# Will this change to a Trainium2 kernel pass its check?

The kernel runs 3 model parts in a row (sdxl, openelm, qwen317) on the 8 cores of one Trainium2 chip. It is written with Tile and Bass and kept as a source tree under src/, which a build step joins into one file. The check builds it, runs it in the instruction-level simulator with the race detector on, and compares the outputs with a reference. The source before the change passes.

## The change

~~~diff
--- a/src/openelm/ffn.py
+++ b/src/openelm/ffn.py
@@ -27,7 +27,7 @@
     t = k.t
     with section(k, "openelm_ffn") as s:
         s.act.eng.preload_act_table(Act.Silu)
-        warm(s, 10, "e_ffn")
+        warm(s, 16, "e_ffn")
         clear(s, t["y1R"])
         own(s, t["y0R"], t["y0"])
         s.finished(s.pool, t["y0R"], t["y0"])
--- a/src/qwen317/ffn.py
+++ b/src/qwen317/ffn.py
@@ -65,7 +65,7 @@
         s.early(s.act, reads=("vecs1",), writes=("q_hT", "q_sil"))
         s.early(s.dve, reads=("vecs1",), writes=("q_hT", "q_hn"))
         s.seal(s.act, s.dve)
-        warm(s, 18, "q_ffn")
+        warm(s, 9, "q_ffn")
         down(s, *up(s, gains(s)))
         s.finished(s.pe, t["q_hT"], t["q_wg"], t["q_wu"], t["q_hn"], t["q_hid"], t["q_wdn"], t["ident"])
         s.finished(s.act, t["q_hR"], t["q_hT"], t["vecs1"], t["q_sil"], t["epsc"], *k.pair)
--- a/src/schedule.py
+++ b/src/schedule.py
@@ -12,13 +12,6 @@
     for table in (s_plan.BANKS, e_plan.BANKS, q_plan.BANKS):
         k.t.plan_banks(table)
     return Stream(k, s_loads.loads(k) | e_loads.loads(k) | q_loads.loads(k))
-def probe(k, name, out):
-    if name:
-        with section(k, "probe_" + name) as s:
-            s.pool.did(s.pool.eng.keepalive_nop([s.pool.eng.lower_ap(k.t[name][:])]))
-            s.finished(s.pool, name)
-    with k.tc.collective(replica_groups=[list(range(8))], shared_outs=[k.t[out][:]], sems=0, stream=f"probe{name}") as cc:
-        cc.wait_entry_barrier(synchronizes=[])
 def run(k):
     stream = plan(k)
     with k.tc.manual_schedule():
@@ -31,9 +24,6 @@
         qkv.exchange(k)
         setup.load(k)
         attn.run(k)
-        probe(k, "s_wckv", "q_xn")
-        probe(k, "s_wcq", "q_xn")
-        probe(k, None, "mixS")
         attn.exchange(k)
         stream.go("wco", "gate", "up", hold=["opR", "ckR", "cvR"])
         rows.run(k)
--- a/src/sdxl/ffn.py
+++ b/src/sdxl/ffn.py
@@ -35,7 +35,7 @@
     t = k.t
     with section(k, "sdxl_ffn") as s:
         s.act.eng.preload_act_table(Act.Gelu_apprx_tanh)
-        warm(s, 20, "ffn")
+        warm(s, 30, "ffn")
         clear(s, t["y0R"])
         make_orders(s)
         tables.make(s)
--- a/src/sdxl/plan.py
+++ b/src/sdxl/plan.py
@@ -4,8 +4,8 @@
     "qkv": [("spare", (6,), ()), ("k", (4, 5), ()), ("v", (7, 0), ()), ("q", (1, 2), ()), ("last", (3,), ()), ("mem", (4, 5), ("k",))],
     "attn": [("scores", (0, 1), ()), ("turned", (2, 3), ()), ("mixed", (4, 5, 4), ()), ("spare", (7,), ()), ("product", (6,), ()),
              ("out0", (0, 1, 7), ("scores", "spare")), ("out1", (3, 5, 6), ("turned", "mixed", "product"))],
-    "rows": [("sums", (0, 1), ()), ("spread", (2, 3, 4, 5, 6, 7, 2, 3), ()), ("vectors", (4,), ("spread",)), ("small", (2,), ("spread",)),
-             ("turned", (3, 2), ("spread", "small")), ("spare", (6,), ("spread",))],
+    "rows": [("sums", (0, 1), ()), ("spread", (2, 3, 4, 5), ()), ("vectors", (7,), ()), ("small", (2,), ("spread",)),
+             ("turned", (3, 2), ("spread", "small")), ("spare", (6,), ())],
     "cross": [("keys_turned", (7, 6), ()), ("queries", (4, 5), ()), ("queries_turned", (6, 7), ("keys_turned",)), ("scores", (0, 1, 2), ()),
               ("turned", (0, 1, 2), ("scores",)), ("spare", (3,), ()), ("mixed", (6, 7, 6), ("queries_turned",)), ("next", (4, 5), ("queries",))],
     "ffn": [("spare", (7,), ()), ("ring", tuple(range(8)), ("spare",))],
--- a/src/sdxl/rows.py
+++ b/src/sdxl/rows.py
@@ -13,13 +13,15 @@
 def spread(s):
     t, put = s.k.t, []
     for i in range(4):
-        pair, lane = t.pair_of("rows", "spread", i), (s.dve, s.act)[i % 2]
-        if i == 3:
-            s.pe.wait(*put[0])
+        pair, lane = t.pair_of("rows", "spread", i % 2), (s.dve, s.act)[i % 2]
+        if i == 2:
+            warm(s, 3, "rows")
+        if i > 1:
+            s.pe.wait(*put[i - 2])
         n = add_row(s, pair, t["rows6"][:, 2 + i, :], alone=True)
         put.append((lane, lane.take(s.pe, n, halves(t["norm4"][:, i, :]), pair[:, :, 0:320])))
-    s.pe.wait(*put[1])
     copied = turn_vectors(s, 1, t.bank("rows", "vectors"))()
+    warm(s, 4, "rows")
     s.pe.wait(*put[2])
     s.pe.wait(*put[3])
     return copied
@@ -39,7 +41,6 @@
         sums = t.pair_of("rows", "sums")
         start_from(s, sums, t["xr"], t["ident"], t["rows6"][:, 0, :])
         copied = spread(s)
-        warm(s, 8, "rows")
         n = add_partial(s, sums)
         n, kept = norm(s, sums, n, 0, t["c_xn"], t["h2T"])
         cross.turn_keys(s, copied)
~~~

## Review

The diff rewrites spread in src/sdxl/rows.py, halves the spread banks in src/sdxl/plan.py, and drops probe from src/schedule.py. This read of src/sdxl/rows.py asks which engine orders each bank's reuse in spread, and where warm and the callers stand around it.

~~~text
$ cat -n src/sdxl/rows.py | sed -n '1,70p'
1	from src.common.consts import turn_vectors
2	from src.common.fold import add_row, halves, layer_norm, project, start_from, turn
3	from src.common.order import section
4	from src.common.warm import warm
5	from src.sdxl import cross
6	from src.sdxl.config import EPS, KT
7	def keep(s, pair):
8	    return s.dve.did(s.dve.eng.tensor_copy(halves(s.k.t["resid"][:]), pair[:, :, 0:320]))
9	def norm(s, sums, n, i, xn, out):
10	    t = s.k.t
11	    n = layer_norm(s, sums, n, t["norm4"][:, 2 * i, :], t["norm4"][:, 2 * i + 1, :], t["xg"], xn, t["stl"], t.bank("rows", "small"), "rows", EPS)
12	    return turn(s, xn, [(s.dve, m) for m in n], out, t.banks("rows", "turned")), keep(s, sums)
13	def spread(s):
14	    t, put = s.k.t, []
15	    for i in range(4):
16	        pair, lane = t.pair_of("rows", "spread", i), (s.dve, s.act)[i % 2]
17	        if i == 3:
18	            s.pe.wait(*put[0])
19	        n = add_row(s, pair, t["rows6"][:, 2 + i, :], alone=True)
20	        put.append((lane, lane.take(s.pe, n, halves(t["norm4"][:, i, :]), pair[:, :, 0:320])))
21	    s.pe.wait(*put[1])
22	    copied = turn_vectors(s, 1, t.bank("rows", "vectors"))()
23	    s.pe.wait(*put[2])
24	    s.pe.wait(*put[3])
25	    return copied
26	def add_partial(s, pair):
27	    t, counts = s.k.t, []
28	    for b in range(2):
29	        for g in range(4):
30	            for h in range(2):
31	                for c in range(2):
32	                    lanes = slice(64 * c + 32 * h, 64 * c + 32 * h + 32)
33	                    inst = s.pe.eng.matmul(pair[lanes, b, 0:320], t["permS"][0:64, 64 * c:64 * c + 32], t["opR"][:, 2 * g + h, 320 * b:320 * b + 320], start=False, stop=g == 3)
34	        counts.append(s.pe.did(inst))
35	    return counts
36	def run(k):
37	    t = k.t
38	    with section(k, "rows") as s:
39	        sums = t.pair_of("rows", "sums")
40	        start_from(s, sums, t["xr"], t["ident"], t["rows6"][:, 0, :])
41	        copied = spread(s)
42	        warm(s, 8, "rows")
43	        n = add_partial(s, sums)
44	        n, kept = norm(s, sums, n, 0, t["c_xn"], t["h2T"])
45	        cross.turn_keys(s, copied)
46	        q = cross.queries(s, n)
47	        sums = t.pair_of("cross", "next")
48	        mixed = cross.attend(s, q, kept)
49	        for (a, b), ready in mixed:
50	            s.pe.wait(*ready)
51	            n = project(s, sums, lambda i: t["cmT"][:, i, :], lambda i: t["s_wco"][:, i, :], range(a, b), first=False, last=b == KT)
52	        n, kept = norm(s, sums, n, 1, t["f_xn"], t["h3S"])
53	        for lane, m in zip((s.act, s.dve), n):
54	            s.ready(lane, m, t["h3S"])
55	        s.finished(s.pe, "opR", "permS", "xr", "rows6", "lanes2", "resid", "identf", "ident", "pair2", "h2T", "s_wco", "ckR", "cq", "cqT", "ckT",
56	                   "cvR", "cP", "cPT", "cmT", "c_xn", "f_xn", "stl", "vstage1", *k.pair)
57	        s.seal(s.act)
58	        s.finished(s.act, "cq", "stl", "epsc", "stc", "cP", "cPT", "cmT", "ckT", "h2T", "cqT", "norm4", *k.pair)
59	        s.finished(s.dve, "resid", "norm4", "xg", "vecs1", "h2T", "cq", "cqT", "ckT", "stc", "stl", "cP", "cPT", "cmT",
60	                   "c_xn", "f_xn", *k.pair)
~~~

The diff adds pe waits on put[i - 2] that guard bank reuse; vectors now takes bank 7, spare keeps bank 6, and the separate put[1] wait after the loop is gone. Where are turn_vectors, turn_keys and probe defined and used, and where are warm, pair_of, plan_banks and add_row defined across src?

~~~text
$ grep -rnE 'turn_vectors|turn_keys|def warm|def pair_of|def plan_banks|def add_row|probe|def start_from|def banks?\b|keepalive|def layer_norm|def take|def wait\b|def finished' src
src/sdxl/cross_kv.py:23:    def take(self):
src/sdxl/cross.py:7:def turn_keys(s, free):
src/sdxl/rows.py:1:from src.common.consts import turn_vectors
src/sdxl/rows.py:22:    copied = turn_vectors(s, 1, t.bank("rows", "vectors"))()
src/sdxl/rows.py:45:        cross.turn_keys(s, copied)
src/sdxl/ln1.py:2:from src.common.consts import turn_vectors, vec
src/sdxl/ln1.py:41:    copy = turn_vectors(s, 0, t.bank("ln1", "vectors"))
src/schedule.py:15:def probe(k, name, out):
src/schedule.py:17:        with section(k, "probe_" + name) as s:
src/schedule.py:18:            s.pool.did(s.pool.eng.keepalive_nop([s.pool.eng.lower_ap(k.t[name][:])]))
src/schedule.py:20:    with k.tc.collective(replica_groups=[list(range(8))], shared_outs=[k.t[out][:]], sems=0, stream=f"probe{name}") as cc:
src/schedule.py:34:        probe(k, "s_wckv", "q_xn")
src/schedule.py:35:        probe(k, "s_wcq", "q_xn")
src/schedule.py:36:        probe(k, None, "mixS")
src/common/warm.py:1:def warm(s, n, stage):
src/common/arena.py:11:    def plan_banks(self, table):
src/common/arena.py:19:    def banks(self, stage, use):
src/common/arena.py:21:    def bank(self, stage, use, i=0):
src/common/arena.py:23:    def pair_of(self, stage, use, i=0):
src/common/banks.py:5:    def take(self):
src/common/stream.py:26:                k.sp.keepalive_nop([k.sp.lower_ap(k.t[name][:])])
src/common/order.py:13:    def wait(self, lane, n=None):
src/common/order.py:24:    def take(self, pe, n, out, src, scale=None):
src/common/order.py:35:    def finished(self, lane, *tensors):
src/common/order.py:38:        for nop, tensors in ((lane.eng.keepalive_nop, reads), (lane.eng.clobber_nop, writes)):
src/common/consts.py:66:def turn_vectors(s, group, bank):
src/common/fold.py:6:def start_from(s, pair, resid, ident, bias):
src/common/fold.py:10:def add_row(s, pair, row, alone=False):
src/common/fold.py:26:def layer_norm(s, pair, n, gain, bias, xg, xn, st, small, stage, eps):
~~~

The grep places turn_vectors at src/common/consts.py:66, turn_keys at src/sdxl/cross.py:7, and plan_banks at src/common/arena.py:11. Which instructions does turn_vectors put on pe into its bank, which lane copies them out, and what does copied carry?

~~~text
$ cat -n src/common/consts.py | sed -n '30,86p'
30	def make(s):
31	    t, dve = s.k.t, s.dve
32	    s.k.eps = {}
33	    for i, e in enumerate((1e-5, 1e-6)):
34	        s.k.eps[e] = t["epsc"][:, i:i + 1]
35	        dve.did(dve.eng.memset(s.k.eps[e], e))
36	    dve.did(dve.eng.tensor_copy(t["ident"][:, :], t["identf"][:, :]))
37	    s.finished(dve, "identf", "ident", "epsc")
38	def make_pairs(s):
39	    t, pool = s.k.t, s.pool
40	    identf, pair2, pair4, lanes = t["identf"], t["pair2"], t["pair4"], t["lanes2"]
41	    n = pool.did(pool.eng.memset(lanes[:], 1.0))
42	    for sign, base in ((1, 0), (-1, 63)):
43	        pool.wait(pool, n)
44	        n = pool.did(pool.eng.affine_select(out=lanes[:], in_=lanes[:], pattern=[[sign, 128]], compare_op=Alu.is_ge, fill=0.0, base=base, channel_multiplier=-64 * sign))
45	    pool.did(pool.eng.tensor_copy(t["permS"][:, :].rearrange("p (c m t) -> p c m t", c=2, m=4), identf[:, :].rearrange("p (m c t) -> p c m t", m=4, c=2)))
46	    do = lambda inst: pool.wait(pool, pool.did(inst))
47	    do(pool.eng.tensor_tensor(out=pair2[:, 0:64], in0=identf[:, 0:64], in1=identf[:, 64:128], op=Alu.add))
48	    do(pool.eng.tensor_tensor(out=pair4[:, 0:32], in0=pair2[:, 0:32], in1=pair2[:, 32:64], op=Alu.add))
49	    do(pool.eng.tensor_scalar(out=pair2[:, 0:64], in0=pair2[:, 0:64], scalar1=0.5, scalar2=None, op0=Alu.mult))
50	    pool.did(pool.eng.tensor_copy(pair2[:, 64:128], pair2[:, 0:64]))
51	    for q in range(1, 4):
52	        pool.did(pool.eng.tensor_copy(pair4[:, 32 * q:32 * q + 32], pair4[:, 0:32]))
53	    s.finished(pool, identf, pair2, pair4, lanes, t["permS"])
54	def make_orders(s):
55	    t, pool = s.k.t, s.pool
56	    identf = t["identf"]
57	    pool.did(pool.eng.tensor_copy(t["permE"][:, :].rearrange("p (q m t) -> p q m t", q=4, m=2), identf[:, :].rearrange("p (m q t) -> p q m t", m=2, q=4)))
58	    pool.did(pool.eng.tensor_copy(t["pickQ"][:, :].rearrange("p (q t) -> p q t", q=4), identf[:, :].rearrange("p (q e) -> p q e", q=4)[:, :, 0:16]))
59	    s.finished(pool, identf, t["permE"], t["pickQ"])
60	def small_loads(k, group):
61	    out, stage = [], k.t[f"vstage{group}"]
62	    for name, (a, _) in places(group).items():
63	        _, rows, width, _ = VECTORS[name]
64	        out.append((stage, stage[0:rows, a:a + width], k.ins[name].rearrange("(r n) -> r n", r=rows)))
65	    return out
66	def turn_vectors(s, group, bank):
67	    t, ps, last = s.k.t, bank.bitcast(BF16), 0
68	    for name, (a, b) in places(group).items():
69	        _, rows, width, tiles = VECTORS[name]
70	        for i in range(tiles):
71	            col = b + rows * i
72	            inst = s.pe.eng.transpose(ps[:, 8 * last:8 * last + rows], t[f"vstage{group}"][0:rows, a + i:a + width:tiles], t["ident"][0:rows, 0:rows])
73	            last += 1
74	    m = s.pe.did(inst)
75	    def copy():
76	        s.dve.wait(s.pe, m)
77	        n, last = 0, 0
78	        for name, (a, b) in places(group).items():
79	            _, rows, width, tiles = VECTORS[name]
80	            src = ps[:, 8 * last:8 * (last + tiles)].rearrange("p (i n) -> p i n", n=8)[:, :, 0:rows]
81	            n = s.dve.did(s.dve.eng.tensor_copy(t[f"vecs{group}"][:, b:b + rows * tiles].rearrange("p (i n) -> p i n", n=rows), src))
82	            last += tiles
83	        return n
84	    return copy
85	def vec(k, name, i=0, n=1):
86	    group = VECTORS[name][0]
~~~

The same grep places plan_banks at src/common/arena.py:11 and pair_of at line 23. How does plan_banks check the third field of each entry, and is pair_of counted in pairs of the tuple, so that indices 0 and 1 cover banks 2 to 5?

~~~text
$ cat -n src/common/arena.py | sed -n '1,60p'
1	from concourse import mybir
2	F32, BF16 = mybir.dt.float32, mybir.dt.bfloat16
3	SLAB = 212480
4	SIZE = {F32: 4, BF16: 2}
5	class Arena:
6	    def __init__(self, nc, steps):
7	        self.nc, self.steps, self.regions, self.at, self.uses = nc, steps, [], {}, {}
8	        slab = nc.alloc_sbuf_tensor("arena", [128, SLAB // 4], F32)
9	        self.base = nc.lookup_mloc(slab).addr
10	        self.pair = [nc.alloc_psum_tensor(f"pair{i}", [128, 2, 512], F32) for i in range(4)]
11	    def plan_banks(self, table):
12	        for stage, uses in table.items():
13	            holder = {}
14	            for use, banks, leaving in uses:
15	                for q in banks:
16	                    assert holder.get(q, use) in (use, *leaving), f"{stage}: {use} takes bank {q} of {holder[q]}"
17	                    holder[q] = use
18	            self.uses[stage] = {use: banks for use, banks, _ in uses}
19	    def banks(self, stage, use):
20	        return [self.pair[q // 2][:, q % 2, :] for q in self.uses[stage][use]]
21	    def bank(self, stage, use, i=0):
22	        return self.banks(stage, use)[i]
23	    def pair_of(self, stage, use, i=0):
24	        a, b = self.uses[stage][use][2 * i:2 * i + 2]
25	        assert a % 2 == 0 and b == a + 1
26	        return self.pair[a // 2]
27	    def place(self, name, offset, shape, dtype, first, last):
28	        size = SIZE[dtype]
29	        for n in shape[1:]:
30	            size *= n
31	        a, b = self.steps.index(first), self.steps.index(last)
32	        assert a <= b and name not in self.at, f"{name}: {first} comes after {last}, or a name used twice"
33	        assert offset % 32 == 0 and offset + size <= SLAB, f"{name}: [{offset}, {offset + size}) does not fit"
34	        for other, lo, hi, c, d in self.regions:
35	            clash = offset < hi and lo < offset + size and a <= d and c <= b
36	            assert not clash, f"{name} and {other} share bytes while both are live"
37	        self.regions.append((name, offset, offset + size, a, b))
38	        self.at[name] = self.nc.alloc_sbuf_tensor_at(name, list(shape), dtype, offset=self.base + offset)
39	    def place_all(self, table):
40	        for row in table:
41	            self.place(*row)
42	    def __getitem__(self, name):
43	        return self.at[name]
~~~

Both questions are answered: turn_vectors transposes into its bank on pe and copies out on dve, returning that dve count, and arena.py:24 slices pairs, so indices 0 and 1 are banks 2-3 and 4-5. Does turn_keys, whose keys_turned uses banks 7 and 6 in the diff's table, wait on copied before it writes bank 7?

~~~text
$ cat -n src/sdxl/cross.py | sed -n '1,60p'
1	from src.common.arena import BF16
2	from src.common.fold import halves, project, start_from, turn as turn_rows
3	from src.common.softmax import divide, exponentials, minus_max
4	from src.common.warm import warm
5	from src.sdxl.config import KT, SCALE
6	GROUPS = ((0, 4), (4, 4), (8, 2))
7	def turn_keys(s, free):
8	    t, pe, act = s.k.t, s.pe, s.act
9	    pe.wait(s.dve, free)
10	    ck = t["ckR"][:].rearrange("p r f -> p (r f)")
11	    for a, n, bank in ((0, 8, 0), (8, 2, 1)):
12	        view = t.bank("cross", "keys_turned", bank).bitcast(BF16).rearrange("p (k n) -> p k n", k=8)
13	        for i in range(n):
14	            inst = pe.eng.transpose(view[:, i, :], ck[:, 128 * (a + i):128 * (a + i) + 128], t["ident"][:, :])
15	        n_ = pe.did(inst)
16	        act.take(pe, n_, t["ckT"][:, a:a + n, :], view[:, 0:n, :])
17	def queries(s, n):
18	    t, pe, act, dve = s.k.t, s.pe, s.act, s.dve
19	    p = t.pair_of("cross", "queries")
20	    pe.wait(act, n[0])
21	    pe.wait(dve, n[1])
22	    n = project(s, p, lambda i: t["h2T"][:, i, :], lambda i: t["s_wcq"][:, i, :], range(KT))
23	    s.ready(pe, n[1], t["s_wcq"])
24	    cq = halves(t["cq"][:])
25	    act.take(pe, n[0], cq[:, 0, :], p[:, 0, 0:320], SCALE)
26	    d = dve, dve.take(pe, n[1], cq[:, 1, :], p[:, 1, 0:320], SCALE)
27	    pe.wait(act)
28	    return turn_rows(s, t["cq"], (d, d), t["cqT"], t.banks("cross", "queries_turned"))
29	def attend(s, q, kept):
30	    k, t, pe, act, dve = s.k, s.k.t, s.pe, s.act, s.dve
31	    st = t["stc"]
32	    nmax, tot, inv = st[:, 0:10], st[:, 10:20], st[:, 20:30]
33	    banks, turned_in = t.banks("cross", "scores"), t.banks("cross", "turned")
34	    cv = t["cvR"][:].rearrange("p r f -> p (r f)")
35	    scored, exps = [], []
36	    def softmax(g):
37	        b0, n = GROUPS[g]
38	        ps, m = scored[g]
39	        cols = slice(b0, b0 + n)
40	        m = minus_max(s, m, ps[:, 0:n, :], nmax[:, cols])
41	        exps.append(exponentials(s, m, [ps[:, b, :] for b in range(n)], [t["cP"][:, b, :] for b in range(b0, b0 + n)], nmax[:, cols], tot[:, cols]))
42	    def normalize(g):
43	        b0, n = GROUPS[g]
44	        cols = slice(b0, b0 + n)
45	        return divide(s, exps[g], [t["cP"][:, b, :] for b in range(b0, b0 + n)], tot[:, cols], inv[:, cols])
46	    def turn(g, n, lane):
47	        pe.wait(dve, n)
48	        b0, n = GROUPS[g]
49	        pt = turned_in[g].bitcast(BF16).rearrange("p (b n) -> p b n", b=8)
50	        for b in range(n):
51	            inst = pe.eng.transpose(pt[:, b, :], t["cP"][:, b0 + b, :], t["ident"][:, :])
52	        return lane, lane.take(pe, pe.did(inst), t["cPT"][:, b0:b0 + n, :], pt[:, 0:n, :])
53	    def mix(g, put, lane):
54	        b0, n = GROUPS[g]
55	        pe.wait(*put)
56	        mp = t.bank("cross", "mixed", g).rearrange("p (b n) -> p b n", b=8)
57	        for b in range(n):
58	            for p in range(2):
59	                i = b0 + b
60	                inst = pe.eng.matmul(mp[64 * p:64 * p + 64, b, :], cv[:, 128 * i + 64 * p:128 * i + 64 * p + 64], t["cPT"][:, i, 64 * p:64 * p + 64], start=True, stop=True)
~~~

The grep placed start_from, add_row and layer_norm in src/common/fold.py. Does add_row with alone=True write a whole fresh row and return a count for each half, and on which waits do small and turned take banks 2 and 3?

~~~text
$ cat -n src/common/fold.py | sed -n '1,75p'
1	from src.common.arena import BF16
2	from src.common.kernel import Act, Alu
3	from src.common.warm import warm
4	def halves(ap):
5	    return ap.rearrange("p (a n) -> p a n", a=2)
6	def start_from(s, pair, resid, ident, bias):
7	    for b in range(2):
8	        s.pe.eng.matmul(pair[:, b, 0:320], ident[:, :], resid[:, 320 * b:320 * b + 320], start=True, stop=False)
9	    add_row(s, pair, bias)
10	def add_row(s, pair, row, alone=False):
11	    for b in range(2):
12	        inst = s.pe.eng.matmul(pair[:, b, 0:320], s.k.t["lanes2"][:, :], row[:, 320 * b:320 * b + 320], start=alone, stop=alone)
13	    return s.pe.did(inst)
14	def project(s, pair, lhs, w, steps, first=True, last=True):
15	    pe, counts = s.pe, []
16	    for b in range(2):
17	        for i in steps:
18	            for c in range(2):
19	                col = 640 * c + 320 * b
20	                inst = pe.eng.matmul(pair[64 * c:64 * c + 64, b, 0:320], lhs(i), w(i)[:, col:col + 320],
21	                                     start=first and i == steps[0], stop=last and i == steps[-1])
22	        if last:
23	            counts.append(pe.did(inst))
24	    return counts
25	PIECES = ((0, 3), (3, 5))
26	def layer_norm(s, pair, n, gain, bias, xg, xn, st, small, stage, eps):
27	    k, pe, act, dve = s.k, s.pe, s.act, s.dve
28	    bn, mom, tot = st[:, 0:12].rearrange("p (a b) -> p a b", b=6), st[:, 12:14], st[:, 14:18]
29	    warm(s, 5, stage)
30	    for b in range(2):
31	        dve.wait(pe, n[b])
32	        m = dve.did(dve.eng.bn_stats(out=bn[:, b, :], in_=pair[:, b, 0:320]))
33	    dve.wait(dve, m)
34	    dve.wait(dve, dve.did(dve.eng.bn_aggr(out=mom, in_=bn)))
35	    m = dve.did(dve.eng.scalar_tensor_tensor(out=mom[:, 1:2], in0=mom[:, 0:1], scalar=mom[:, 0:1], in1=mom[:, 1:2], op0=Alu.mult, op1=Alu.add))
36	    pe.wait(dve, m)
37	    m = pe.did(pe.eng.matmul(small[:, 0:2], k.t["pair2"][:, :], mom, start=True, stop=True))
38	    warm(s, 6, stage)
39	    dve.wait(pe, m)
40	    dve.wait(dve, dve.did(dve.eng.tensor_copy(tot[:, 0:2], small[:, 0:2])))
41	    m = dve.did(dve.eng.scalar_tensor_tensor(out=tot[:, 2:3], in0=tot[:, 0:1], scalar=tot[:, 0:1], in1=tot[:, 1:2], op0=Alu.mult, op1=Alu.subtract))
42	    act.wait(dve, m)
43	    r = tot[:, 3:4]
44	    act.wait(act, act.did(act.eng.activation(r, tot[:, 2:3], Act.Ln, scale=-1.0, bias=k.eps[eps])))
45	    a = act.did(act.eng.activation(r, r, Act.Exp, scale=-0.5))
46	    dve.wait(dve, dve.did(dve.eng.scalar_tensor_tensor(out=halves(xg[:]), in0=pair[:, :, 0:320], scalar=tot[:, 0:1], in1=halves(gain), op0=Alu.subtract, op1=Alu.mult)))
47	    dve.wait(act, a)
48	    pieces = [slice(128 * a, 128 * b) for a, b in PIECES]
49	    return [dve.did(dve.eng.scalar_tensor_tensor(out=xn[:, c], in0=xg[:, c], scalar=r, in1=bias[:, c], op0=Alu.mult, op1=Alu.add)) for c in pieces]
50	def turn(s, xn, ready, out, banks):
51	    pe, done = s.pe, []
52	    for (a, b), bank, n, lane in zip(PIECES, banks, ready, (s.act, s.dve)):
53	        ps = bank.bitcast(BF16)[:, 0:128 * (b - a)].rearrange("p (j n) -> p j n", j=b - a)
54	        pe.wait(*n)
55	        for j in range(a, b):
56	            inst = pe.eng.transpose(ps[:, j - a, :], xn[:, 128 * j:128 * j + 128], s.k.t["ident"][:, :])
57	        done.append(lane.take(pe, pe.did(inst), out[:].rearrange("p (c j) n -> p j c n", c=2)[:, a:b], ps.rearrange("p j (c n) -> p j c n", c=2)))
58	    return done
~~~

Bank 7 is answered: cross.py:9 makes pe wait for dve count copied ahead of its transposes, and fold.py:13 gives add_row one pe count for both halves. Bank 2 is reused at fold.py:37. Do take, wait and finished in src/common/order.py, from the grep, order reuse by counts?

~~~text
$ cat -n src/common/order.py | sed -n '1,75p'
1	from contextlib import contextmanager
2	from concourse import mybir
3	class Lane:
4	    def __init__(self, name, eng, sem):
5	        self.name, self.eng, self.sem = name, eng, sem
6	        self.start()
7	    def start(self):
8	        self.n, self.seen = 0, {}
9	    def did(self, inst):
10	        inst.then_inc(self.sem, 1)
11	        self.n += 1
12	        return self.n
13	    def wait(self, lane, n=None):
14	        n = lane.n if n is None else n
15	        if self.seen.get(lane.name, 0) < n:
16	            self.eng.wait_ge(lane.sem, n)
17	            self.seen[lane.name] = n
18	    def copy(self, out, src, scale=None):
19	        if self.name == "act":
20	            return self.did(self.eng.copy(out, src) if scale is None else self.eng.activation(out, src, mybir.ActivationFunctionType.Copy, scale=scale))
21	        if scale is None:
22	            return self.did(self.eng.tensor_copy(out, src))
23	        return self.did(self.eng.tensor_scalar(out=out, in0=src, scalar1=scale, scalar2=None, op0=mybir.AluOpType.mult))
24	    def take(self, pe, n, out, src, scale=None):
25	        self.wait(pe, n)
26	        return self.copy(out, src, scale)
27	class Section:
28	    def __init__(self, k, done):
29	        self.k, self.done, self.last, self.sealed = k, done, [], []
30	        self.pe, self.act, self.dve, self.pool = (k.lanes[n] for n in ("pe", "act", "dve", "pool"))
31	        for lane in k.lanes.values():
32	            lane.start()
33	    def ready(self, lane, n, *tensors):
34	        self.done.setdefault((lane.sem, n), []).extend(t[:] for t in tensors)
35	    def finished(self, lane, *tensors):
36	        self.last.append((lane, [self.k.t[t] if isinstance(t, str) else t for t in tensors]))
37	    def early(self, lane, reads=(), writes=()):
38	        for nop, tensors in ((lane.eng.keepalive_nop, reads), (lane.eng.clobber_nop, writes)):
39	            if tensors:
40	                nop([lane.eng.lower_ap((self.k.t[t] if isinstance(t, str) else t)[:]) for t in tensors])
41	    def seal(self, *lanes):
42	        self.sealed += lanes
43	    def close(self):
44	        for lane in self.sealed:
45	            mark = self.k.t["seal_" + lane.name]
46	            lane.did(lane.eng.copy(mark[:], self.k.t["epsc"][0:1, 0:1]) if lane.name == "act" else lane.eng.memset(mark[:], 0.0))
47	            self.finished(lane, mark)
48	        for lane, tensors in self.last:
49	            self.ready(lane, lane.n, *tensors)
50	@contextmanager
51	def section(k, name):
52	    done = {}
53	    with k.tc.tile_critical(name=name, done=done):
54	        s = Section(k, done)
55	        yield s
56	        s.close()
~~~

take waits on pe's count, wait makes its own engine wait on the named lane's semaphore, and section passes name and done to tile_critical; how that orders entry against attn was not shown here. The removed probe is the remaining large change. In src/schedule.py, which steps stand around the three probes, and which tiles and stream loads do the steps after them hold?

~~~text
$ cat -n src/schedule.py | sed -n '1,65p'
1	from src.common import consts, setup
2	from src.common.order import section
3	from src.common.stream import Stream
4	from src.openelm import attn as e_attn, ffn as e_ffn, hand_over, loads as e_loads, plan as e_plan, qkv as e_qkv, tables
5	from src.qwen317 import ffn as q_ffn, intake as q_intake, loads as q_loads, plan as q_plan
6	from src.sdxl import attn, ffn, loads as s_loads, plan as s_plan, qkv, rows
7	STEPS = ["setup", "s_self", "s_ckv", "s_mix", "s_oproj", "s_cq", "s_rows", "s_ag", "s_ffn", "s_rs", "e_in", "e_kv", "e_attn", "e_ag", "e_ffn", "e_rs",
8	         "q_in", "q_ag", "q_ffn", "q_rs", "q_sum", "end"]
9	def plan(k):
10	    for table in (consts.REGIONS, s_plan.REGIONS, e_plan.REGIONS, q_plan.REGIONS):
11	        k.t.place_all(table)
12	    for table in (s_plan.BANKS, e_plan.BANKS, q_plan.BANKS):
13	        k.t.plan_banks(table)
14	    return Stream(k, s_loads.loads(k) | e_loads.loads(k) | q_loads.loads(k))
15	def probe(k, name, out):
16	    if name:
17	        with section(k, "probe_" + name) as s:
18	            s.pool.did(s.pool.eng.keepalive_nop([s.pool.eng.lower_ap(k.t[name][:])]))
19	            s.finished(s.pool, name)
20	    with k.tc.collective(replica_groups=[list(range(8))], shared_outs=[k.t[out][:]], sems=0, stream=f"probe{name}") as cc:
21	        cc.wait_entry_barrier(synchronizes=[])
22	def run(k):
23	    stream = plan(k)
24	    with k.tc.manual_schedule():
25	        stream.go("x", "qkv")
26	        stream.go("ckv", "wo", "wcq")
27	        setup.load_first(k)
28	        with section(k, "constants") as s:
29	            consts.make(s)
30	        qkv.run(k)
31	        qkv.exchange(k)
32	        setup.load(k)
33	        attn.run(k)
34	        probe(k, "s_wckv", "q_xn")
35	        probe(k, "s_wcq", "q_xn")
36	        probe(k, None, "mixS")
37	        attn.exchange(k)
38	        stream.go("wco", "gate", "up", hold=["opR", "ckR", "cvR"])
39	        rows.run(k)
40	        ffn.gather(k)
41	        setup.burst(k, "small_tables", k.pool, tables.small_loads(k))
42	        stream.go("down", "e_qkv", "e_wo", hold=["h3Ra", "h3Rb"])
43	        ffn.run(k)
44	        ffn.exchange(k)
45	        hand_over.finish(k)
46	        stream.go("e_up", hold=["rsR"])
47	        with e_qkv.exchange(k):
48	            hand_over.run(k)
49	        stream.go("q_gate0", "q_gate1", hold=["kvR"])
50	        e_attn.run(k)
51	        e_ffn.gather(k)
52	        stream.go("e_down", "q_up0", "q_up1", hold=["e_hRa", "e_hRb"])
53	        with e_ffn.exchange(k):
54	            e_ffn.run(k)
55	        stream.go("q_down0", hold=["e_rsR"])
56	        q_intake.run(k)
57	        q_ffn.gather(k)
58	        q_intake.own_out(k)
59	        q_intake.send_out(k)
60	        stream.go("q_down1", hold=["q_hR"])
61	        hand_over.store_out(k)
62	        q_intake.store_out(k)
63	        q_ffn.run(k)
64	        q_ffn.exchange(k)
65	        q_ffn.finish(k)
~~~

The schedule lines show the steps around the probes, whose collectives name q_xn and mixS and whose tiles are s_wckv and s_wcq. Where across src are these four tiles placed, loaded, read and exchanged, and which collectives and barriers exist?

~~~text
$ grep -rnE 'tc\.collective|entry_barrier|synchronizes|"mixS"|"s_wckv"|"s_wcq"|"q_xn"|eng\..*"spare"|"spare"' src
src/sdxl/cross_kv.py:19:            inst = s.pe.eng.matmul(self.ps.rearrange("p (a n) -> p a n", a=2), t["memT"][:, kk, :], t["s_wckv"][:, :, kk, :], start=kk == 0, stop=kk == KT_MEM - 1)
src/sdxl/cross.py:22:    n = project(s, p, lambda i: t["h2T"][:, i, :], lambda i: t["s_wcq"][:, i, :], range(KT))
src/sdxl/cross.py:23:    s.ready(pe, n[1], t["s_wcq"])
src/sdxl/attn.py:67:        self.mixes[i] = s.act.take(s.pe, self.mixed, order(t["mixS"][0:m, i, :], "m r t"), order(mp[0:m, :], "r m t"))
src/sdxl/attn.py:75:                inst = s.pe.eng.matmul(ps[:, 0:width], t["mixS"][0:rows, i, 128 * m:128 * m + 128], t["s_wo"][0:rows, i, a:a + width], start=i == 0, stop=i == 2)
src/sdxl/attn.py:112:        s.finished(s.pe, "qT", "kTo", "kTr", "qT2", "kTo2", "kTr2", "vo", "vr", "P", "PT", "ident", "mixS", "s_wo", "memT", "s_wckv")
src/sdxl/attn.py:114:        s.finished(s.act, "P", "PT", "mixS", "st2", "epsc", *k.pair)
src/sdxl/plan.py:3:    "ln1": [("turned", (0, 1, 2), ()), ("vectors", (7,), ()), ("spare", (6,), ())],
src/sdxl/plan.py:4:    "qkv": [("spare", (6,), ()), ("k", (4, 5), ()), ("v", (7, 0), ()), ("q", (1, 2), ()), ("last", (3,), ()), ("mem", (4, 5), ("k",))],
src/sdxl/plan.py:5:    "attn": [("scores", (0, 1), ()), ("turned", (2, 3), ()), ("mixed", (4, 5, 4), ()), ("spare", (7,), ()), ("product", (6,), ()),
src/sdxl/plan.py:6:             ("out0", (0, 1, 7), ("scores", "spare")), ("out1", (3, 5, 6), ("turned", "mixed", "product"))],
src/sdxl/plan.py:8:             ("turned", (3, 2), ("spread", "small")), ("spare", (6,), ("spread",))],
src/sdxl/plan.py:10:              ("turned", (0, 1, 2), ("scores",)), ("spare", (3,), ()), ("mixed", (6, 7, 6), ("queries_turned",)), ("next", (4, 5), ("queries",))],
src/sdxl/plan.py:11:    "ffn": [("spare", (7,), ()), ("ring", tuple(range(8)), ("spare",))],
src/sdxl/plan.py:12:    "sum": [("sums", (6, 7), ()), ("spare", (4,), ())],
src/sdxl/plan.py:18:    ("s_wckv", 19200, [128, 2, 16, 160], BF16, "setup", "s_self"),
src/sdxl/plan.py:21:    ("s_wcq", 60160, [128, 10, 1280], BF16, "setup", "s_cq"),
src/sdxl/plan.py:51:    ("mixS", 52480, [128, 3, 256], BF16, "s_self", "s_self"),
src/sdxl/loads.py:13:    out["ckv"] += [(t["s_wckv"], t["s_wckv"][:, i].rearrange("p (g j) n -> p g j n", j=RUN), runs(ins[n], KT_MEM // RUN, RUN))
src/qwen317/intake.py:18:        v, m, _ = rms_turn(s, ps, n, t["q_xn"], t["ste"], t.bank("q_intake", "small"), t.bank("q_intake", "turned"), EPS)
src/qwen317/intake.py:25:        s.finished(pe, *(t[x] for x in ("e_rsR", "identf", "ident", "permE", "pair4", "resid", "y1", "q_xn", "ste")), *k.pair[0:3])
src/qwen317/intake.py:26:        s.finished(s.act, *(t[x] for x in ("q_xn", "ste", "epsc")), *k.pair[0:3])
src/qwen317/intake.py:27:        s.finished(dve, *(t[x] for x in ("q_xn", "ste", "resid")), *k.pair[0:3])
src/qwen317/plan.py:4:    "q_ffn": [("gated", (0, 1, 2, 3), ()), ("turned", (4, 5), ()), ("spare", (7,), ()), ("down", (6, 7, 0, 1), ("gated", "spare"))],
src/qwen317/plan.py:5:    "q_sum": [("sums", (2, 3), ()), ("spare", (4,), ())],
src/qwen317/plan.py:15:    ("q_xn", 177152, [128, 512], BF16, "q_in", "q_in"),
src/schedule.py:20:    with k.tc.collective(replica_groups=[list(range(8))], shared_outs=[k.t[out][:]], sems=0, stream=f"probe{name}") as cc:
src/schedule.py:21:        cc.wait_entry_barrier(synchronizes=[])
src/schedule.py:34:        probe(k, "s_wckv", "q_xn")
src/schedule.py:35:        probe(k, "s_wcq", "q_xn")
src/schedule.py:36:        probe(k, None, "mixS")
src/common/warm.py:4:    bank = s.k.t.bank(stage, "spare")
src/common/outputs.py:10:    with k.tc.collective(replica_groups=ALL, shared_outs=[dst[:] for dst, _ in pairs], sems=len(pairs), stream=name) as cc:
src/common/outputs.py:16:                cc.wait_entry_barrier(synchronizes=[])
src/common/exchange.py:10:    with k.tc.collective(replica_groups=ALL, shared_outs=acquire, sems=1) as cc:
src/common/exchange.py:13:    with k.tc.collective(replica_groups=ALL, shared_outs=[ap for _, acquire in groups for ap in acquire], sems=len(groups)) as cc:
src/common/exchange.py:18:    with k.tc.collective(replica_groups=ALL, shared_outs=acquire, sems=1) as cc:
src/common/exchange.py:23:        with k.tc.collective(replica_groups=ALL, shared_outs=[dst for dst, _ in pairs], sems=len(pairs)) as cc:
src/common/exchange.py:38:    with k.tc.collective(replica_groups=ALL, shared_outs=[dst[:] for dst, _ in pairs], sems=len(pairs), stream=name) as cc:
src/openelm/plan.py:3:    "e_intake": [("picked", (0,), ()), ("small", (1,), ()), ("turned", (2,), ()), ("spare", (7,), ())],
(43 lines in all)
~~~

The schedule lines put the probes between attn.run and attn.exchange, and the grep, which printed 40 of 43 lines, puts the collectives in src/schedule.py, src/common/exchange.py and outputs.py. Hazards open: warm's bank 6, entry against attn's pairs, and peers' writes without the probe barriers. What do the collectives in src/common/exchange.py acquire and wait for before they write to peers?

~~~text
$ cat -n src/common/exchange.py | sed -n '1,60p'
1	from contextlib import contextmanager
2	from src.common.peers import arms, route
3	ALL = [list(range(8))]
4	def issue(cc, recv, sends, acquire, block=False):
5	    inc = 0
6	    for dst, src, kind, pattern, sizes in sends:
7	        inc += cc.remote_dma_broadcast_einops(dst, src, remote_sem=recv, sizes=sizes or None, **{kind: pattern})
8	    cc.wait_inc(recv, inc, acquire=acquire, block_collective=block)
9	def send(k, sends, acquire, block=False):
10	    with k.tc.collective(replica_groups=ALL, shared_outs=acquire, sems=1) as cc:
11	        issue(cc, *cc.sems, sends, acquire, block)
12	def send_groups(k, groups):
13	    with k.tc.collective(replica_groups=ALL, shared_outs=[ap for _, acquire in groups for ap in acquire], sems=len(groups)) as cc:
14	        for recv, (sends, acquire) in zip(cc.sems, groups):
15	            issue(cc, recv, sends, acquire)
16	@contextmanager
17	def around(k, sends, acquire):
18	    with k.tc.collective(replica_groups=ALL, shared_outs=acquire, sems=1) as cc:
19	        yield
20	        issue(cc, *cc.sems, sends, acquire)
21	def all_gather(k, pairs, block=False, apart=False):
22	    if apart:
23	        with k.tc.collective(replica_groups=ALL, shared_outs=[dst for dst, _ in pairs], sems=len(pairs)) as cc:
24	            counts = [cc.remote_dma_broadcast_einops(dst, src, remote_sem=recv, repeat="R p f -> S p R f") for recv, (dst, src) in zip(cc.sems, pairs)]
25	            for recv, count, (dst, _) in zip(cc.sems, counts, pairs):
26	                cc.wait_inc(recv, count, acquire=[dst], block_collective=True)
27	        return
28	    send(k, [(dst, src, "repeat", "R p f -> S p R f", {}) for dst, src in pairs], [dst for dst, _ in pairs], block)
29	def sums_to_owners(dst, tiles, parts):
30	    rows = 16 * parts
31	    return [(dst[rows * m:rows * m + rows].rearrange_multi_partition("(c t) r f -> c t r f", c=parts), src[:], "rearrange",
32	             "R (S t) (c f) -> S c t R f", dict(c=parts)) for m, src in enumerate(tiles)]
33	def scatter_sums(k, dst, tiles, parts):
34	    send(k, sums_to_owners(dst, tiles, parts), [dst[:]])
35	def scatter_around(k, dst, tiles, parts):
36	    return around(k, sums_to_owners(dst, tiles, parts), [dst[:]])
37	def to_sibling(k, name, pairs):
38	    with k.tc.collective(replica_groups=ALL, shared_outs=[dst[:] for dst, _ in pairs], sems=len(pairs), stream=name) as cc:
39	        for rank, arm in arms(k):
40	            keywords, engines = route(arm, rank, rank ^ 1)
41	            for recv, (dst, src) in zip(cc.sems, pairs):
42	                cc.remote_dma(dst[:], src[:], remote_sem=recv, **keywords)
43	            for recv, (dst, _) in zip(cc.sems, pairs):
44	                cc.wait_inc(recv, engines, acquire=[dst[:]])
~~~

The grep found s_wckv, s_wcq and mixS in src/sdxl/plan.py at lines 18, 21 and 51. Which bytes and steps do these three tiles, opR, ckR, cvR and the tiles loaded after attn occupy, and do any of them overlap?

~~~text
$ cat -n src/sdxl/plan.py | sed -n '1,75p'
1	from src.common.arena import F32, BF16
2	BANKS = {
3	    "ln1": [("turned", (0, 1, 2), ()), ("vectors", (7,), ()), ("spare", (6,), ())],
4	    "qkv": [("spare", (6,), ()), ("k", (4, 5), ()), ("v", (7, 0), ()), ("q", (1, 2), ()), ("last", (3,), ()), ("mem", (4, 5), ("k",))],
5	    "attn": [("scores", (0, 1), ()), ("turned", (2, 3), ()), ("mixed", (4, 5, 4), ()), ("spare", (7,), ()), ("product", (6,), ()),
6	             ("out0", (0, 1, 7), ("scores", "spare")), ("out1", (3, 5, 6), ("turned", "mixed", "product"))],
7	    "rows": [("sums", (0, 1), ()), ("spread", (2, 3, 4, 5, 6, 7, 2, 3), ()), ("vectors", (4,), ("spread",)), ("small", (2,), ("spread",)),
8	             ("turned", (3, 2), ("spread", "small")), ("spare", (6,), ("spread",))],
9	    "cross": [("keys_turned", (7, 6), ()), ("queries", (4, 5), ()), ("queries_turned", (6, 7), ("keys_turned",)), ("scores", (0, 1, 2), ()),
10	              ("turned", (0, 1, 2), ("scores",)), ("spare", (3,), ()), ("mixed", (6, 7, 6), ("queries_turned",)), ("next", (4, 5), ("queries",))],
11	    "ffn": [("spare", (7,), ()), ("ring", tuple(range(8)), ("spare",))],
12	    "sum": [("sums", (6, 7), ()), ("spare", (4,), ())],
13	}
14	REGIONS = [
15	    ("s_wq", 0, [128, 10, 320], BF16, "setup", "s_self"),
16	    ("s_wk", 6400, [128, 10, 320], BF16, "setup", "s_self"),
17	    ("s_wv", 12800, [128, 10, 320], BF16, "setup", "s_self"),
18	    ("s_wckv", 19200, [128, 2, 16, 160], BF16, "setup", "s_self"),
19	    ("s_wo", 29440, [128, 3, 1280], BF16, "setup", "s_self"),
20	    *((f"opS{m}", 47360 + 2560 * m, [128, 1280], BF16, "s_self", "s_mix") for m in range(2)),
21	    ("s_wcq", 60160, [128, 10, 1280], BF16, "setup", "s_cq"),
22	    ("s_wco", 85760, [128, 10, 1280], BF16, "setup", "s_rows"),
23	    ("s_wg", 0, [128, 10, 640], BF16, "s_mix", "s_ffn"),
24	    ("s_wu", 12800, [128, 10, 640], BF16, "s_mix", "s_ffn"),
25	    ("s_wdn", 111360, [128, 5, 1280], BF16, "s_mix", "s_ffn"),
26	    ("permS", 130304, [128, 128], BF16, "setup", "e_in"),
27	    ("stl", 132352, [128, 20], F32, "s_rows", "s_rows"),
28	    ("resid", 133376, [128, 640], F32, "s_oproj", "end"),
29	    ("rows6", 166912, [2, 6, 640], BF16, "setup", "s_rows"),
30	    ("row_down", 135936, [2, 640], BF16, "setup", "e_in"),
31	    ("norm4", 161792, [128, 4, 640], BF16, "s_rows", "s_rows"),
32	    ("xg", 199680, [128, 640], F32, "s_rows", "s_rows"),
33	    ("opR", 37120, [64, 8, 640], BF16, "s_self", "s_oproj"),
34	    ("ckR", 141312, [128, 8, 160], BF16, "s_self", "s_rows"),
35	    ("cvR", 143872, [128, 8, 160], BF16, "s_self", "s_rows"),
36	    ("h3Ra", 146432, [128, 8, 320], BF16, "s_ag", "s_ffn"),
37	    ("h3Rb", 151552, [128, 8, 320], BF16, "s_ag", "s_ffn"),
38	    ("rsR", 156672, [128, 8, 640], BF16, "s_rs", "e_in"),
39	    ("y0R", 166912, [128, 8, 640], BF16, "s_ffn", "end"),
40	    *((f"x{j}", 156672 + 2560 * j, [128, 1280], BF16, "setup", "s_self") for j in range(2)),
41	    *((f"xn{j}", 161792 + 2560 * j, [128, 1280], BF16, "s_self", "s_self") for j in range(2)),
42	    ("st1", 132608, [128, 64], F32, "s_self", "s_self"),
43	    ("st2", 132864, [128, 30], F32, "s_self", "s_self"),
44	    ("hT", 177152, [128, 10, 256], BF16, "s_self", "s_self"),
45	    *((name, a, [128, 2, 256], BF16, "s_self", "s_self") for name, a in (("qT", 187392), ("kTo", 188928), ("kTr", 190464))),
46	    *((name, a, [64, 256], BF16, "s_self", "s_self") for name, a in (("qT2", 188416), ("kTo2", 189952), ("kTr2", 191488))),
47	    ("vo", 192000, [128, 2, 320], BF16, "s_self", "s_self"),
48	    ("vr", 193280, [128, 2, 320], BF16, "s_self", "s_self"),
49	    ("P", 194560, [128, 4, 512], BF16, "s_self", "s_self"),
50	    ("PT", 198656, [128, 3, 4, 256], BF16, "s_self", "s_self"),
51	    ("mixS", 52480, [128, 3, 256], BF16, "s_self", "s_self"),
52	    ("xr", 204800, [128, 640], BF16, "setup", "s_oproj"),
53	    ("mem", 111360, [128, 2048], BF16, "setup", "s_self"),
54	    ("memT", 115456, [128, 16, 128], BF16, "s_self", "s_self"),
55	    ("ckvS", 146432, [128, 320], BF16, "s_self", "s_mix"),
56	    ("ckT", 179712, [128, 10, 128], BF16, "s_rows", "s_rows"),
57	    ("c_xn", 182272, [128, 640], BF16, "s_rows", "s_rows"),
58	    ("h2T", 183552, [128, 10, 64], BF16, "s_rows", "s_rows"),
59	    ("cq", 184832, [128, 640], BF16, "s_rows", "s_rows"),
60	    ("cqT", 186112, [128, 10, 64], BF16, "s_rows", "s_rows"),
61	    ("cmT", 187392, [128, 10, 64], BF16, "s_rows", "s_rows"),
62	    ("cP", 194560, [128, 10, 128], BF16, "s_rows", "s_rows"),
63	    ("cPT", 197120, [128, 10, 128], BF16, "s_rows", "s_rows"),
64	    ("stc", 132864, [128, 32], F32, "s_rows", "s_rows"),
65	    ("f_xn", 177152, [128, 640], BF16, "s_rows", "s_rows"),
66	    ("h3S", 178432, [128, 10, 64], BF16, "s_rows", "s_ag"),
67	    ("hid", 187392, [128, 5, 512], BF16, "s_ffn", "s_ffn"),
68	    ("gel", 192512, [128, 2, 512], BF16, "s_ffn", "s_ffn"),
69	    *((f"rsS{m}", 194560 + 2560 * m, [128, 1280], BF16, "s_ffn", "s_rs") for m in range(4)),
70	    ("y0", 204800, [128, 640], BF16, "e_in", "end"),
71	]
~~~

opR, ckR and cvR overlap neither each other nor s_wckv, s_wcq or mixS: opR ends at 37120 + 8 x 640 x 2 = 47360, and 141312 + 8 x 160 x 2 = 143872 ends ckR where cvR begins. exchange.py names no explicit barrier in send, send_groups or around. Does the library in lib/concourse issue an entry barrier by itself before a collective's first remote write?

~~~text
$ grep -rnE 'entry_barrier|[Ee]ntry barrier' lib/concourse
(library or docs, not printed)
~~~

The listed lines of lib/concourse did not show the code that issues the barrier, so that question stays open. Bank hazards in rows, apart from warm's bank 6 and entry against attn's pairs, are closed. Still open: warm's body, section entry against attn, and the collective barrier. Does the changed kernel pass in the check?

## Verdict

1. The change uses two spread pairs twice, puts vectors in bank 7, adds and moves warm matmuls, and removes the three probes.
2. Spread reuse: formerly put[0] alone guarded bank 2-3 at i == 3. Now pe waits put[i - 2] before i = 2 and i = 3, and take (order.py:24-26) reads after pe's count (fold.py:13). Closed.
3. Vectors: put[1] guarded bank 4. Bank 7 has no other user in the new rows table, and cross.py:9 waits copied (consts.py:76-83) before keys_turned takes bank 7. Closed.
4. Banks 2-3 for small and turned, and 4-5 for queries: the pe waits on put[2] and put[3] still precede fold.py:37 and cross.py:22. Closed. arena.py:11-18 accepts the new rows table: bank 2 goes from spread to small to turned, and spare and vectors take unused banks.
5. Warm: spare is bank 6; the warms in spread and in the first norm precede keys_turned in pe order, while those of the second norm (rows.py:52, fold.py:29 and 38) follow it. The body of warm.py was not read, so larger counts stay open, likely timing alone.
6. Probes: opR [37120, 47360), ckR [141312, 143872) and cvR [143872, 146432) share no bytes with s_wckv, s_wcq or mixS. attn.exchange likely keeps its own automatic barrier; the code that issues it was not read, so this is open and weighs most. Section entry against attn's pairs is open too, likely ordered by tile_critical through k.pair. The likely outcome is that it passes.

Forecast: passes.

## The check

~~~text
tile_stack_sdxl_openelm_qwen317.py: 41 modules, 1655 lines
Relative error of output 0 in the simulator: 4.892e-03
Relative error of output 1 in the simulator: 6.229e-03
Relative error of output 2 in the simulator: 7.330e-03
1 passed
~~~

## What the pass rests on

The check passed, with relative errors of 4.892e-03, 6.229e-03 and 7.330e-03, which agrees with the verdict but does not show why. In spread, two bank pairs now serve four rows, so the wait on put[i - 2] is the new guard. Does its removal bring a race on the reused pairs?

In spread, pe.wait(*put[i - 2]) makes pe wait until the lane that copied row i - 2 into norm4 has finished reading the pair before add_row overwrites that pair. Pairs 0 and 1 of spread are banks 2-3 and 4-5, read by dve and by act. In spread, pe has no other wait before rows 2 and 3, so without this one the matmul of row 2 has no order after the dve copy of row 0, and row 3 none after the act copy of row 1. A data race is the likely failure.

~~~diff
--- a/src/sdxl/rows.py
+++ b/src/sdxl/rows.py
@@ -16,8 +16,6 @@
         pair, lane = t.pair_of("rows", "spread", i % 2), (s.dve, s.act)[i % 2]
         if i == 2:
             warm(s, 3, "rows")
-        if i > 1:
-            s.pe.wait(*put[i - 2])
         n = add_row(s, pair, t["rows6"][:, 2 + i, :], alone=True)
         put.append((lane, lane.take(s.pe, n, halves(t["norm4"][:, i, :]), pair[:, :, 0:320])))
     copied = turn_vectors(s, 1, t.bank("rows", "vectors"))()
~~~

The build should succeed, and the race detector should stop the run with RaceCondition between a pe matmul of add_row and a dve or act copy on banks 2-3 or 4-5 in spread.

~~~text
tile_stack_sdxl_openelm_qwen317.py: 41 modules, 1653 lines
E   concourse.bass_interp.WorkerRaceCondition: Worker process crashed during simulation: 1 (exit code 1), 2 (exit code 1), 3 (exit code 1), 4 (exit code 1), 5 (exit code 1), 6 (exit code 1), 7 (exit code 1), 8 (exit code 1)
E   Worker 1 raised bass_rust.PsumBankConflict: PSUM bank conflict (core 0): PE WRITE(pair1) and the earlier DVE READ(pair1) both use PSUM bank 2, partitions 0-31, and nothing orders them: the earlier instruction is DVE instruction #66 and engine PE is only synchronized with DVE instructions through #65. Two engines may not access one 2048-byte PSUM bank within the same 32-partition quadrant at the same time, reads included and whether or not their bytes overlap (here partitions 0-127 on DVE and 0-127 on PE): the bank is one single-ported RAM per partition and the hardware does not arbitrate. On trn2 the NEFF runs to completion and NRT reports TRAINIUM_NC_ERROR_TYPE_PSUM_COLLISION (NRT_EXEC_COMPLETED_WITH_ERR, code 1004), a colliding read can return corrupted data and a colliding Activation or DVE write is mostly dropped; measured for every pairing of a PE write, an Activation read or write and a DVE read or write in one block, clean across quadrants and across banks. Order the two with a semaphore wait, or put them on different banks. (neuron-cc's scheduler fences such pairs, in a p
E   Prior Instruction I-2403 : DVE TensorCopy wait:S[DMAHOSTGEN0_88]>=16 out=[dt.bfloat16@timed_kernel/norm4_125_set:[[2560, 128], [1, 640]]] in=[dt.float32@pair1_set:[[1024, 128], [512, 2], [1, 320]]]  update:S[lane_dve]++1 layer=timed_kernel
E   Current Instruction I-2411 :  PE Matmult out=[dt.float32@pair1_set:[[1024, 128], [1, 320]]] in=[dt.bfloat16@timed_kernel/rows6_123_set+2560:[[3840, 2], [1, 320]], dt.bfloat16@timed_kernel/lanes2_106_set:[[128, 2], [1, 128]]] start_tensor_calc=True stop_tensor_calc=True tile_size=(32, 128) tile_position=(0, 0)  layer=timed_kernel
E   Prior READ AP: PhysicalAccessPattern(ap=[[1024, 128], [512, 2], [1, 320]], offset=0, dtype=dt.float32, dynamic_ap_info=None, memref='pair1', memsetref='pair1_set', shape_register=None, bass_ap=None)
E   Current WRITE AP: PhysicalAccessPattern(ap=[[1024, 128], [1, 320]], offset=0, dtype=dt.float32, dynamic_ap_info=None, memref='pair1', memsetref='pair1_set', shape_register=None, bass_ap=None)
E   Prior Instruction Traceback:
E     File "test_sim_stack_sdxl_openelm_qwen317.py", line 1161, in test_tile_stack_sdxl_openelm_qwen317
E       _rtest()
E     File "test_sim_stack_sdxl_openelm_qwen317.py", line 867, in test_tile_stack_sdxl_openelm_qwen317
E       _ret = tile_stack_sdxl_openelm_qwen317_kernel(tc, ins, outs)
E     File "src/main.py:13, in tile_stack_sdxl_openelm_qwen317_kernel
E       schedule__run(common_kernel__Kernel(tc, ins, outs, schedule__STEPS))
E     File "src/schedule.py:29, in schedule__run
E       sdxl_rows__run(k)
E     File "src/sdxl/rows.py:41, in sdxl_rows__run
E       copied = sdxl_rows__spread(s)
E     File "src/sdxl/rows.py:20, in sdxl_rows__spread
E       put.append((lane, lane.take(s.pe, n, common_fold__halves(t["norm4"][:, i, :]), pair[:, :, 0:320])))
E     File "src/common/order.py:26, in take
E       return self.copy(out, src, scale)
E     File "src/common/order.py:22, in copy
E       return self.did(self.eng.tensor_copy(out, src))
E   Current Instruction Traceback:
E     File "test_sim_stack_sdxl_openelm_qwen317.py", line 1161, in test_tile_stack_sdxl_openelm_qwen317
E       _rtest()
E     File "test_sim_stack_sdxl_openelm_qwen317.py", line 867, in test_tile_stack_sdxl_openelm_qwen317
E       _ret = tile_stack_sdxl_openelm_qwen317_kernel(tc, ins, outs)
E     File "src/main.py:13, in tile_stack_sdxl_openelm_qwen317_kernel
E       schedule__run(common_kernel__Kernel(tc, ins, outs, schedule__STEPS))
E     File "src/schedule.py:29, in schedule__run
E       sdxl_rows__run(k)
E     File "src/sdxl/rows.py:41, in sdxl_rows__run
E       copied = sdxl_rows__spread(s)
E     File "src/sdxl/rows.py:19, in sdxl_rows__spread
E       n = common_fold__add_row(s, pair, t["rows6"][:, 2 + i, :], alone=True)
E     File "src/common/fold.py:12, in common_fold__add_row
E       inst = s.pe.eng.matmul(pair[:, b, 0:320], s.k.t["lanes2"][:, :], row[:, 320 * b:320 * b + 320], start=alone, stop=alone)
E   (The other workers' errors are in this exception's `raised`, and on stderr.)
1 failed
~~~

## Why

In src/sdxl/rows.py, the changed spread uses pair1 (banks 2 and 3) for rows 0 and 2 and pair2 (banks 4 and 5) for rows 1 and 3. Before each reuse, pe waits on put[i - 2], the count of the copy into norm4; with these waits the check passed. With both removed, worker 1 reported PsumBankConflict on bank 2 between the dve copy at rows.py:20 and the later matmul issued through rows.py:19, pe being synchronized with dve only through #65, not #66. The runs do not isolate the wait for row 3, the vectors' move to bank 7, the warm counts or the removed probes.

In these versions, spread held where pe waited for a pair's copy before writing that pair again, and failed where that wait was removed.

Read before the verdict: src/sdxl/rows.py:1-70, src/common/consts.py:30-86, src/common/arena.py:1-60, src/sdxl/cross.py:1-60, src/common/fold.py:1-75, src/common/order.py:1-75, src/schedule.py:1-65, src/common/exchange.py:1-60, src/sdxl/plan.py:1-75.
